# Will this change to a Trainium2 kernel pass its check?

The kernel runs 3 model parts in a row (opt350, modernb, gemma1b) on the 8 cores of one Trainium2 chip. It is written with Tile and Bass and kept as a source tree under src/, which a build step joins into one file. The check builds it, runs it in the instruction-level simulator with the race detector on, and compares the outputs with a reference. The source before the change passes.

## The change

~~~diff
--- a/src/schedule.py
+++ b/src/schedule.py
@@ -11,10 +11,13 @@
 from src.opt350 import layer as opt
 from src.opt350 import plan as opt_plan
 from src.opt350.config import PEERS
-def store(cx, out, own, slots, rows):
+def store(cx, out, own, slots, rows, lo, hi):
     nc = cx.nc
-    nc.sync.dma_start(out=out[0:rows, :], in_=own)
-    nc.sync.dma_start(out=out[rows:8 * rows, :].rearrange("(r p) f -> p r f", p=rows), in_=slots[:], cond=cx.sp.pid == 0)
+    nc.sync.dma_start(out=out[lo:hi, :], in_=own[lo:hi, :])
+    theirs = out[rows:8 * rows, :].rearrange("(r p) f -> p r f", p=rows)[lo:hi]
+    nc.sync.dma_start(out=theirs, in_=slots[lo:hi], cond=cx.sp.pid == 0)
+def to_zero_rows(cx, slots, src, lo, hi, long=False):
+    return exchange.to_zero(cx, [slots[lo:hi, r, :] for r in range(7)], src[lo:hi, :], long=long)
 def run(tc, ins, outs):
     nc = tc.nc
     cx = Core(tc, ins, outs)
@@ -50,25 +53,27 @@
         opt.down_own(cx, t)
         gemma.projections(cx, g, t)
         modernb.keys(cx, m, t.y0, t.y0_marks, lambda: opt.rest(cx, t))
-    modernb.queries(cx, m)
-    gemma.turn_first(cx, g, t)
-    modernb.windows(cx, m, acc)
+    with to_zero_rows(cx, y0_in, t.y0, 0, 48):
+        modernb.queries(cx, m)
+        gemma.turn_first(cx, g, t)
+        modernb.windows(cx, m, acc)
     modernb.attention(cx, m, acc)
     gemma.attention_weights(cx, g, m)
+    store(cx, outs[0], t.y0, y0_in, 96, 0, 48)
     with exchange.alltoall(cx, g.rows[:], m.rows[:], "R (S t) c -> S (R t) c"):
         modernb.feed(cx, m, acc)
-    with exchange.to_zero(cx, [y1_in[:, r, :] for r in range(7)], m.y1[:]):
+    with to_zero_rows(cx, y1_in, m.y1, 0, 48):
         modernb.out(cx, m, acc)
         gemma.turn_second(cx, g)
     x2 = g.x2[:].rearrange("p j c -> p (j c)")
     with exchange.gather(cx, g.x2all[:].rearrange("p r j c -> p r (j c)"), x2, "R p c -> S p R c"):
         gemma.attention(cx, g, m)
-    store(cx, outs[1], m.y1[:], y1_in, 48)
-    with exchange.to_zero(cx, [y0_in[:, r, :] for r in range(7)], t.y0[:], long=True):
+    store(cx, outs[1], m.y1, y1_in, 48, 0, 48)
+    with to_zero_rows(cx, y0_in, t.y0, 48, 96, long=True):
         gemma.arrived(cx, g)
     with exchange.to_zero(cx, [g.parts[:, r, :] for r in range(7)], g.part_out[:]):
         gemma.feed(cx, g)
-    store(cx, outs[0], t.y0[:], y0_in, 96)
+    store(cx, outs[0], t.y0, y0_in, 96, 48, 96)
     gemma.last(cx, g)
     nc.sync.dma_start(out=outs[2][:, :], in_=g.y2[:])
 
~~~

## Review

The diff splits the sending of t.y0 to core 0 into rows 0 to 48, sent early, and rows 48 to 96, sent late, with a store between. What does src/schedule.py show of the tiles y0_in, y1_in, t and m and of their pools and order?

~~~text
$ cat -n src/schedule.py | sed -n '1,80p'
1	from types import SimpleNamespace
2	from src.common import exchange
3	from src.common.arena import F32
4	from src.common.consts import build_consts32, place_consts
5	from src.common.core import Core
6	from src.common.section import section
7	from src.gemma1b import layer as gemma
8	from src.gemma1b import plan as gemma_plan
9	from src.modernb import layer as modernb
10	from src.modernb import plan as modernb_plan
11	from src.opt350 import layer as opt
12	from src.opt350 import plan as opt_plan
13	from src.opt350.config import PEERS
14	def store(cx, out, own, slots, rows):
15	    nc = cx.nc
16	    nc.sync.dma_start(out=out[0:rows, :], in_=own)
17	    nc.sync.dma_start(out=out[rows:8 * rows, :].rearrange("(r p) f -> p r f", p=rows), in_=slots[:], cond=cx.sp.pid == 0)
18	def run(tc, ins, outs):
19	    nc = tc.nc
20	    cx = Core(tc, ins, outs)
21	    cx.side = SimpleNamespace(duo=cx.duos[3], credit=[])
22	    cx.stat = cx.mem.place("stat", "const", 7168, [128, 64], F32)
23	    place_consts(cx)
24	    t, m, g = opt_plan.place(cx), modernb_plan.place(cx), gemma_plan.place(cx)
25	    y0_in = cx.mem.place("y0_in", "west", 0, [96, 7, 1024])
26	    y1_in = cx.mem.place("y1_in", "west", 0, [48, 7, 768])
27	    acc = cx.duos[3]
28	    with exchange.alltoall(cx, t.heads[:], t.mixT[:], "R p (S c) -> S p R c"):
29	        with section(cx, "opt350_heads"):
30	            opt.begin(cx, t)
31	            modernb.begin(cx, m)
32	            build_consts32(cx)
33	            opt.heads(cx, t)
34	    with exchange.four(cx, [t.x1P[:, d, :, :].rearrange("p j c -> p (j c)") for d in range(3)]) as peers:
35	        modernb.constants(cx, m, lambda: opt.open_project(cx, t))
36	        opt.project(cx, t, lambda: modernb.weights(cx, m, 1, [t.heads_in]))
37	        for d in PEERS:
38	            peers.send(d, t.x1T[:].rearrange("p j c -> p (j c)"), d == PEERS[-1])
39	    with exchange.four(cx, [x[:] for x in t.part_in]) as peers:
40	        opt.up_own(cx, t)
41	        opt.up_peers(cx, t)
42	        modernb.weights(cx, m, 2, [t.started])
43	        gemma.first_keys(cx, g, t)
44	        for d in PEERS:
45	            opt.down_peer(cx, t, d)
46	            peers.send(d, t.part_out[d - 1][:], d == PEERS[-1])
47	        modernb.slots(cx, m)
48	    flat = lambda x: x[:].rearrange("p a c -> p (a c)")
49	    with exchange.neighbours(cx, [flat(x) for x in m.kv], flat(m.mine)):
50	        opt.down_own(cx, t)
51	        gemma.projections(cx, g, t)
52	        modernb.keys(cx, m, t.y0, t.y0_marks, lambda: opt.rest(cx, t))
53	    modernb.queries(cx, m)
54	    gemma.turn_first(cx, g, t)
55	    modernb.windows(cx, m, acc)
56	    modernb.attention(cx, m, acc)
57	    gemma.attention_weights(cx, g, m)
58	    with exchange.alltoall(cx, g.rows[:], m.rows[:], "R (S t) c -> S (R t) c"):
59	        modernb.feed(cx, m, acc)
60	    with exchange.to_zero(cx, [y1_in[:, r, :] for r in range(7)], m.y1[:]):
61	        modernb.out(cx, m, acc)
62	        gemma.turn_second(cx, g)
63	    x2 = g.x2[:].rearrange("p j c -> p (j c)")
64	    with exchange.gather(cx, g.x2all[:].rearrange("p r j c -> p r (j c)"), x2, "R p c -> S p R c"):
65	        gemma.attention(cx, g, m)
66	    store(cx, outs[1], m.y1[:], y1_in, 48)
67	    with exchange.to_zero(cx, [y0_in[:, r, :] for r in range(7)], t.y0[:], long=True):
68	        gemma.arrived(cx, g)
69	    with exchange.to_zero(cx, [g.parts[:, r, :] for r in range(7)], g.part_out[:]):
70	        gemma.feed(cx, g)
71	    store(cx, outs[0], t.y0[:], y0_in, 96)
72	    gemma.last(cx, g)
73	    nc.sync.dma_start(out=outs[2][:, :], in_=g.y2[:])
~~~

Lines 25 and 26 of src/schedule.py place y0_in and y1_in both in "west" at offset 0, so their rows 0 to 48 may share bytes. What does src/common/arena.py show of the meaning of "west", of the default dtype of place, and of tracking between tiles that share bytes?

~~~text
$ cat -n src/common/arena.py | sed -n '1,80p'
1	from concourse import mybir
2	BF = mybir.dt.bfloat16
3	F32 = mybir.dt.float32
4	SIZE = {BF: 2, F32: 4}
5	K = 1024
6	BASE = 16896
7	SPANS = {
8	    "const": (BASE, 10 * K),
9	    "east": (BASE + 10 * K, 30 * K),
10	    "mid": (BASE + 40 * K, 16 * K),
11	    "eastmid": (BASE + 10 * K, 46 * K),
12	    "up": (BASE + 56 * K, 32 * K),
13	    "down": (BASE + 88 * K, 32 * K),
14	    "west": (BASE + 120 * K, 51 * K),
15	    "act": (BASE + 171 * K, 36 * K),
16	}
17	class Arena:
18	    def __init__(self, nc):
19	        self.nc = nc
20	        self.placed = {}
21	        self.duos = [nc.alloc_psum_tensor(f"duo{i}", [128, 1024], F32) for i in range(4)]
22	    def place(self, name, span, at, shape, dtype=BF):
23	        first, room = SPANS[span]
24	        size = SIZE[dtype]
25	        for n in shape[1:]:
26	            size *= n
27	        assert at % 32 == 0 and at + size <= room, (name, at, size, room)
28	        t = self.nc.alloc_sbuf_tensor_at(name, list(shape), dtype, offset=first + at)
29	        self.placed[name] = t
30	        return t
31	    def tensors(self):
32	        return [*self.placed.values(), *self.duos]
~~~

src/common/arena.py lines 14 and 23 to 28 put y0_in and y1_in at one address in each partition, sharing bytes in rows 0 to 48. Which semaphores, waits and acquires does to_zero in src/common/exchange.py use?

~~~text
$ cat -n src/common/exchange.py | sed -n '71,130p'
71	@contextmanager
72	def to_zero(cx, slots, src, long=False):
73	    with cx.tc.collective(replica_groups=CHIP, shared_outs=slots, sems=2, alternate_barrier_sems=True,
74	                          stream="long" if long else None) as cc:
75	        yield
76	        cx.in_order()
77	        here, read = cc.sems[0], None if long else cc.sems[1]
78	        for arm in cx.tc.SwitchCoreId(POOL, n=512):
79	            rank = arm.logical % 8
80	            if rank:
81	                to, mask = rank_on_chip(arm, 0)
82	                assert mask & TO_ZERO == TO_ZERO
83	                top_up(cc, arm, here, read, 7)
84	                cc.remote_dma(slots[rank - 1], src, remote_sem=here, pid=to.pnc, routing_id=to.rid, dma_engine_mask=TO_ZERO,
85	                              local_sem=read)
86	                if not long:
87	                    cc.wait_inc(read, 8 * TO_ZERO.bit_count(), acquire_for_writing=[src], block_collective=True)
88	            else:
89	                cc.wait_entry_barrier(synchronizes=slots)
90	        cc.wait_inc(here, 7 * TO_ZERO.bit_count(), acquire=slots)
91	    cx.in_order()
~~~

In src/common/arena.py place takes a span name and an offset, and no line there keeps live tiles apart. Which tiles of src/ lie in "west", at what offsets and sizes?

~~~text
$ grep -rnE '"west"' src
src/gemma1b/plan.py:16:    t.wo = m.place("g_wo", "west", 14336, [128, 8, D])
src/gemma1b/plan.py:17:    t.wdown = m.place("g_wdown", "west", 32768, [128, HT, D])
src/modernb/plan.py:7:    t.wk = m.place("m_wk", "west", 0, [128, KT, D])
src/modernb/plan.py:8:    t.wv = m.place("m_wv", "west", 9216, [128, KT, D])
src/modernb/plan.py:9:    t.wq = m.place("m_wq", "west", 18432, [128, KT, D])
src/modernb/plan.py:10:    t.wo = m.place("m_wo", "west", 27648, [128, KT, D])
src/modernb/plan.py:11:    t.wdown = m.place("m_wdown", "west", 36864, [128, HT, D])
src/schedule.py:25:    y0_in = cx.mem.place("y0_in", "west", 0, [96, 7, 1024])
src/schedule.py:26:    y1_in = cx.mem.place("y1_in", "west", 0, [48, 7, 768])
src/common/arena.py:14:    "west": (BASE + 120 * K, 51 * K),
~~~

The grep lists m_wk at 0 and m_wv at 9216 in "west", under y0_in's bytes 0 to 14336 (7 x 1024 x 2); to_zero waits on cc.sems and acquires slots. Hazards: early arrival over m_wk or m_wv, y1_in over y0_in before its store, t.y0 readiness. Which lines of src/ touch these tiles?

~~~text
$ grep -rnE '\.wk\b|\.wv\b|y0|\by1\b|y1_in|\.wq\b|m_wk|m_wv' src
src/opt350/plan.py:10:    t.wq = m.place("o_wq", "east", 24 * K, [128, KT, 128])
src/opt350/plan.py:11:    t.wk = m.place("o_wk", "east", 26 * K, [128, KT, 128])
src/opt350/plan.py:12:    t.wv = m.place("o_wv", "east", 28 * K, [128, KT, 128])
src/opt350/plan.py:36:    t.y0 = m.place("o_y0", "up", 28 * K, [OWN, D])
src/opt350/plan.py:42:    return [t.x, t.xT, t.wq, t.wk, t.wv, t.qT, t.kT, t.v, t.pT, t.peak, t.shift, t.aug, t.mix, t.rsum, t.mixT,
src/opt350/second_norm.py:8:    t.y0_marks = [features(cx, t, 0, 512), features(cx, t, 512, 768)]
src/opt350/second_norm.py:12:    return affine_rows(cx, t.y0[:, lo:hi], t.tmp[:, lo:hi], acc[0:OWN, lo:hi], st, gain, bias, [rstd])
src/opt350/qkv.py:42:            last = pe.eng.matmul(duo[:, b * 128:(b + 1) * 128], lhsT=t.xT[:, j, at:at + 128], rhs=t.wv[:, j, :],
src/gemma1b/plan.py:13:    t.wq = m.place("g_wq", "up", 0, [128, KT, 1024])
src/gemma1b/plan.py:14:    t.wk = m.place("g_wk", "up", 18432, [128, KT, E])
src/gemma1b/plan.py:15:    t.wv = m.place("g_wv", "up", 23040, [128, KT, E])
src/modernb/layer.py:31:def keys(cx, m, y0, ready, meanwhile):
src/modernb/layer.py:34:        mark = enter(cx, m, y0, ready, duo)
src/modernb/mlp.py:67:    mark = dve.tick(dve.eng.tensor_copy(t.y1[:].rearrange("p (b c) -> p b c", b=2), src))
src/modernb/plan.py:7:    t.wk = m.place("m_wk", "west", 0, [128, KT, D])
src/modernb/plan.py:8:    t.wv = m.place("m_wv", "west", 9216, [128, KT, D])
src/modernb/plan.py:9:    t.wq = m.place("m_wq", "west", 18432, [128, KT, D])
src/modernb/plan.py:53:    t.y1 = m.place("m_y1", "act", 1024, [OWN, D])
src/modernb/enter.py:10:def enter(cx, t, y0, ready, duo):
src/modernb/enter.py:13:    parts = [(y0[:, 0:384], ready[0]), (y0[:, 384:D], ready[1])]
src/modernb/enter.py:16:    mark = dve.tick(dve.eng.tensor_scalar(t.h[:], y0[:, 0:D], st.mean, st.rstd, op0=ALU.subtract, op1=ALU.mult))
src/modernb/enter.py:21:    full = turn_rows(cx, duo[:, 512:512 + KT * OWN], lambda j: y0[:, j * 128:(j + 1) * 128], KT, OWN, cx.odd[:], [])
src/modernb/qkv.py:29:    k = project(cx, t.wk, t.hT, duo[:, 0:N], [w["wk"], *ready])
src/modernb/qkv.py:31:    v = project(cx, t.wv, t.hT, duo2[:, 0:N], [w["wv"]])
src/modernb/qkv.py:41:    q = project(cx, t.wq, t.hT, duo[:, 0:N], [w["wq"]])
src/schedule.py:25:    y0_in = cx.mem.place("y0_in", "west", 0, [96, 7, 1024])
src/schedule.py:26:    y1_in = cx.mem.place("y1_in", "west", 0, [48, 7, 768])
src/schedule.py:52:        modernb.keys(cx, m, t.y0, t.y0_marks, lambda: opt.rest(cx, t))
src/schedule.py:60:    with exchange.to_zero(cx, [y1_in[:, r, :] for r in range(7)], m.y1[:]):
src/schedule.py:66:    store(cx, outs[1], m.y1[:], y1_in, 48)
src/schedule.py:67:    with exchange.to_zero(cx, [y0_in[:, r, :] for r in range(7)], t.y0[:], long=True):
src/schedule.py:71:    store(cx, outs[0], t.y0[:], y0_in, 96)
~~~

The collective in src/common/exchange.py has alternate_barrier_sems and stream arguments, whose handling lies outside src/. Which files of the library define collective, wait_entry_barrier and these arguments?

~~~text
$ grep -rnE 'alternate_barrier_sems|def collective|wait_entry_barrier|shared_outs' lib/concourse
(library or docs, not printed)
~~~

src/modernb/qkv.py lines 29 to 41 read m_wk, m_wv and m_wq for the projections, by the grep of src/. Where do keys, queries, windows, attention and feed stand in src/modernb/layer.py, and on which engines?

~~~text
$ cat -n src/modernb/layer.py | sed -n '1,80p'
1	from concourse import mybir
2	from src.common.consts import N_FIRST, N_ROWS, turn_vectors
3	from src.common.section import section
4	from src.common.tables import load_table
5	from src.modernb import bands, mlp, plan, scores, window
6	from src.modernb import qkv as qkv
7	from src.modernb.enter import enter
8	from src.modernb.mix import mix
9	from src.modernb.probs import close_probs, open_probs
10	from src.modernb.project import add_heads, open_sum, second_norm
11	Gelu = mybir.ActivationFunctionType.Gelu_apprx_tanh
12	def begin(cx, m):
13	    m.w.update(cx.stream.run(plan.loads(cx, m, 0)))
14	    m.edge = cx.mem.place("m_edge", "act", 30 * 1024, [128, 512])
15	    m.tables = bands.load_turns(cx, m)
16	    m.built = bands.build(cx, m, m.edge)
17	    cx.dve.tick(cx.dve.eng.memset(m.v[:, :, :, 64:65], 1.0))
18	def constants(cx, m, first):
19	    with section(cx, "modernb_constants", cx.sp):
20	        first()
21	        cx.read_pids(cx.act)
22	        r, duo = cx.ring.take(cx.pe)
23	        cx.ring.give(r, bands.finish(cx, m, m.edge, m.built, m.tables, duo))
24	        cx.marks["vcols"] = turn_vectors(cx, cx.later_vec, cx.side.duo, N_FIRST, N_ROWS)
25	def slots(cx, m):
26	    with section(cx, "modernb_slots"):
27	        bands.clear_slots(cx, m)
28	def weights(cx, m, batch, after):
29	    with section(cx, f"modernb_weights{batch}"):
30	        m.w.update(cx.stream.run(plan.loads(cx, m, batch), after=after))
31	def keys(cx, m, y0, ready, meanwhile):
32	    with section(cx, "modernb_keys"):
33	        r, duo = cx.ring.take(cx.pe)
34	        mark = enter(cx, m, y0, ready, duo)
35	        cx.ring.give(r, mark, m.xT_mark)
36	        meanwhile()
37	        qkv.keys_values(cx, m, m.w, [mark], [])
38	def queries(cx, m):
39	    with section(cx, "modernb_queries", cx.sp):
40	        cx.read_pids(cx.sp)
41	        m.q_mark = qkv.queries(cx, m, m.w)
42	def windows(cx, m, acc):
43	    with section(cx, "modernb_windows", cx.sp):
44	        m.pad = cx.pool.tick(cx.pool.eng.memset(m.pT[:, 1152:1216], 0.0))
45	        m.opened = scores.open_scores(cx, m, [])
46	        open_sum(cx, m, acc, [])
47	        m.kv_free = [window.cut(cx, cx.dve, m, 0, 6), window.cut(cx, cx.act, m, 6, 6)]
48	def attention(cx, m, acc):
49	    with section(cx, "modernb_attention") as body:
50	        scores.close_scores(cx, m, m.opened, [m.kv_free[0], m.q_mark])
51	        v = window.values(cx, m, [m.kv_free[1]])
52	        probs = open_probs(cx, m, [])
53	        aug = scores.shift(cx, m)
54	        p = close_probs(cx, m, probs, aug)
55	        load_table(cx, Gelu)
56	        mixT = mix(cx, m, [*p, *v, m.pad])
57	        m.heads_free = add_heads(cx, m, m.w, acc, [mixT])
58	        m.h2_mark = second_norm(cx, m, acc, m.heads_free)
59	        body.free([m.heads_free], m.wo)
60	def feed(cx, m, acc):
61	    with section(cx, "modernb_mlp") as body:
62	        hid = mlp.gate_up(cx, m, m.w, [m.h2_mark])
63	        m.up_free = cx.pe.last()
64	        body.free([m.up_free], m.wgate, m.wup)
65	        mlp.down(cx, m, m.w, acc, hid)
66	def out(cx, m, acc):
67	    with section(cx, "modernb_out"):
68	        mlp.turn_out(cx, m, [mlp.keep(cx, m, acc)])
~~~

src/modernb/layer.py lines 31 to 41 put the reads of m_wk and m_wv in keys and that of m_wq in queries. The send of rows 0 to 48 needs those rows of t.y0 written in all columns, and opt.rest runs inside modernb_keys by line 36. src/modernb/layer.py wraps all its functions but begin in section. What does src/common/section.py declare to Tile, and what does free do?

~~~text
$ cat -n src/common/section.py | sed -n '1,80p'
1	from contextlib import contextmanager
2	def names_in(instructions):
3	    aps = [getattr(a, "bass_ap", None) for i in instructions for a in (*i.ins, *i.outs)]
4	    return {ap.tensor.name for ap in aps if ap is not None}
5	class Open:
6	    def __init__(self, cx, closer):
7	        self.cx, self.closer, self.done, self.count = cx, closer, {}, 0
8	    def close(self, tensors):
9	        self.closer.eng.wait_ge(*self.closer.last()).then_inc(self.cx.fin, 1)
10	        self.count += 1
11	        self.done[(self.cx.fin, self.count)] = [t[:] for t in tensors]
12	    def free(self, marks, *tensors):
13	        self.closer.see(*marks)
14	        self.close(tensors)
15	@contextmanager
16	def section(cx, name, closer=None):
17	    nc, closer = cx.nc, closer or cx.pool
18	    cx.in_order()
19	    before = {i.name for i in nc.all_instructions()}
20	    state = Open(cx, closer)
21	    with cx.tc.tile_critical(name=name, done=state.done):
22	        yield state
23	        for lane in cx.lanes:
24	            if lane is not closer and lane.n:
25	                closer.see(lane.last())
26	        seen = names_in(i for i in nc.all_instructions() if i.name not in before)
27	        early = {ap.tensor.name for aps in state.done.values() for ap in aps}
28	        state.close([t for t in cx.mem.tensors() if t.name in seen - early])
29	    cx.in_order()
~~~

src/common/section.py lines 22 to 28 make each section's closer see the last tick of every other lane that has one, and declare done the placed tensors seen in it that were not freed early, so m_wk, m_wv and o_y0 close with modernb_keys. src/common/arena.py line 28 allocates at fixed offsets, and the arena itself does not order tensors that overlap. Where do the library and its stubs treat tensors of different names at one address, or partition ranges, in dependency tracking?

~~~text
$ grep -rnE 'alloc_sbuf_tensor_at|same bytes|overlapping (tensors|bytes|address)|share bytes|write block|partition rang' lib/concourse
(library or docs, not printed)
~~~

The overlap grep pointed to lib/concourse/tile_rust.pyi line 1070, on tensors that share bytes under different names. What do the lines around it say of whether such pairs are tracked, refused or ignored?

~~~text
$ cat -n lib/concourse/tile_rust.pyi | sed -n '1045,1100p'
(library or docs, not printed)
~~~

Hazard open: ordering of y1_in's arrivals behind the store of y0_in's rows 0 to 48. The grep for the collective points to lib/concourse/tile.py. Where does tile.py define collective and the ready signal?

~~~text
$ grep -rnE 'def wait_entry_barrier|def tile_critical|def collective\(|collective_sem(aphore)?s?_?(count|ring)|num_collective|def no_sync_barrier|_ready_signal|replica_group_handshake|ring of' lib/concourse/tile.py
(library or docs, not printed)
~~~

The grep in lib/concourse/tile.py pointed to line 2266 for collective and line 2514, where the ready signals are recorded. Does the ready signal synchronise with earlier local accesses of shared_outs, and with the early store's read of y0_in, which shares bytes with y1_in? Which access list and which waits does the signal carry in the lines before it?

~~~text
$ cat -n lib/concourse/tile.py | sed -n '2445,2524p'
(library or docs, not printed)
~~~

In lib/concourse/tile.py lines 2482 to 2488 the first ready signal takes shared_aps as its release, unless the groups are HBM pairs, and the token. Left open: whether a rearranged three-dimensional access pattern takes one leading slice, as theirs does; it stays likely rather than shown. Does the changed kernel pass?

## Verdict

1. The change opens the block for t.y0 rows 0 to 48 before queries, traces their send behind windows (exchange.py lines 75 to 84), stores them before feed, and leaves rows 48 to 96 in the long stream.
2. Early arrival: y0_in takes bytes 0 to 14336 of "west" (7 x 1024 x 2), over m_wk (0) and m_wv (9216); m_wq starts at 18432, g_wo at 14336. qkv.py lines 29 and 31 read m_wk and m_wv inside modernb_keys, which Pool closes after seeing every other lane that has ticked (section.py lines 17 to 28). The ready signal follows on Pool and releases shared_outs (tile.py lines 2482 to 2487). Closed.
3. Source: opt.rest runs inside modernb_keys, so t.y0 is complete at that close. Closed.
4. Weightiest: y1_in shares rows 0 to 48 with y0_in. The store now precedes y1_in's ready signal, which releases y1_in; tile_rust.pyi lines 1070 to 1076 declare a count of the hazards that were ordered between accessed tensors on common bytes with different names, hand-placed SBUF tensors among them. The signal likely waits for the store's read. Rows 48 to 96 miss y1_in.
5. SP waits in the early store for sends traced before it, so a cycle is unlikely.
6. Open: the leading slice of theirs and the late send from partition 48, whose rules were not shown; both likely accepted.

Forecast: passes.

## The check

~~~text
tile_stack_opt350_modernb_gemma1b.py: 50 modules, 2059 lines
Relative error of output 0 in the simulator: 3.932e-03
Relative error of output 1 in the simulator: 6.187e-03
Relative error of output 2 in the simulator: 8.881e-03
1 passed
~~~

## What the pass rests on

The changed kernel passed, with relative errors of 3.932e-03, 6.187e-03 and 8.881e-03. The weightiest hazard was y1_in lying over rows 0 to 48 of y0_in, with the early store between the two arrivals. Does the check fail when that store is traced behind the arrivals of y1 and their store?

The early store of outs[0] is traced ahead of the block that sends y1, so the ready signal that releases y1_in can follow its read of y0_in. Both tiles start at offset 0 of "west" and share rows 0 to 48. With the store traced behind that of outs[1] on the same SP queue, the seven cores may send y1 while the early rows of y0 still lie unread, and core 0 should then read bytes last written through y1_in: a bad read.

~~~diff
--- a/src/schedule.py
+++ b/src/schedule.py
@@ -59,7 +59,6 @@
         modernb.windows(cx, m, acc)
     modernb.attention(cx, m, acc)
     gemma.attention_weights(cx, g, m)
-    store(cx, outs[0], t.y0, y0_in, 96, 0, 48)
     with exchange.alltoall(cx, g.rows[:], m.rows[:], "R (S t) c -> S (R t) c"):
         modernb.feed(cx, m, acc)
     with to_zero_rows(cx, y1_in, m.y1, 0, 48):
@@ -69,6 +68,7 @@
     with exchange.gather(cx, g.x2all[:].rearrange("p r j c -> p r (j c)"), x2, "R p c -> S p R c"):
         gemma.attention(cx, g, m)
     store(cx, outs[1], m.y1, y1_in, 48, 0, 48)
+    store(cx, outs[0], t.y0, y0_in, 96, 0, 48)
     with to_zero_rows(cx, y0_in, t.y0, 48, 96, long=True):
         gemma.arrived(cx, g)
     with exchange.to_zero(cx, [g.parts[:, r, :] for r in range(7)], g.part_out[:]):
~~~

Bad read: the build should succeed, and in the run worker 1 (core 0) should fail at the store's read of y0_in, whose bytes y1_in should have overwritten by then, likely with the message "potentially conflicting with" naming y1_in.

~~~text
tile_stack_opt350_modernb_gemma1b.py: 50 modules, 2059 lines
E   concourse.bass_interp.WorkerFailure: Worker process crashed during simulation: 1 (exit code 1)
E   Worker 1 raised RuntimeError: Attempt to read data for sbuf tensor timed_kernel/y0_in_244 (id: 156) accessed memory that's potentially conflicting with
E     - timed_kernel/y1_in_245 (debug: Some(OpDebugInfo(OpDebugInfoData { op_name: None, tensorizer_id: None, filename: Some("tile_stack_opt350_modernb_gemma1b.py"), lineno: Some(79), bass_funcname: Some("common_arena__Arena.place"), kernel_name: Some("test_tile_stack_opt350_modernb_gemma1b:timed_kernel"), 
E    [len(self.mem_ids) = 158]
E   caused by RuntimeError: in instruction I-15189: OpDebugInfo(OpDebugInfoData { op_name: None, tensorizer_id: None, filename: Some("tile_stack_opt350_modernb_gemma1b.py"), lineno: Some(1990), bass_funcname: Some("schedule__store"), kernel_name: Some("test_tile_stack_opt350_modernb_gemma1b:timed_kernel"), 
1 failed
~~~

## Why

In src/common/arena.py and src/schedule.py, y0_in and y1_in both start at offset 0 of "west", so they share bytes in rows 0 to 48. The changed kernel passes with the early store of outs[0] traced ahead of the to_zero block that sends y1. Tracing that store behind the store of outs[1] made worker 1 (core 0) fail: a read of y0_in met memory potentially conflicting with y1_in, in an instruction of schedule.py's store. The runs do not isolate which wait holds y1's arrivals behind the early store, and neither printed run varies the early arrival over m_wk and m_wv.

In both versions that passed, the store of what had first arrived in the shared rows was traced ahead of the next block landing in those rows; in the one that failed, it was traced behind.

Read before the verdict: src/schedule.py:1-80, src/common/arena.py:1-80, src/common/exchange.py:71-130, src/modernb/layer.py:1-80, src/common/section.py:1-80, lib/concourse/tile_rust.pyi:1045-1100, lib/concourse/tile.py:2445-2524.
